# Will this change to a Trainium2 kernel pass its check?

The kernel runs 3 model parts in a row (llama1b, internvit, internlm) on the 8 cores of one Trainium2 chip. It is written with Tile and Bass and kept as a source tree under src/, which a build step joins into one file. The check builds it, runs it in the instruction-level simulator with the race detector on, and compares the outputs with a reference. The source before the change passes.

## The change

~~~diff
--- a/src/common/banks.py
+++ b/src/common/banks.py
@@ -13,4 +13,9 @@
         lane.wait(*(b.free if isinstance(b.free, list) else [b.free]))
         b.free = "held"
         return b
+    def row(self, n):
+        if self.n % 8 + n > 8:
+            self.n += -self.n % 8
+        at = self.n % 8
+        return self.tensor[:, at : at + n, :].rearrange("p b n -> p (b n)")
 
--- a/src/common/config.py
+++ b/src/common/config.py
@@ -13,6 +13,6 @@
     mix: str
     mixT: str
     small: str
-    top: int
+    reads: int
     inv: int
 
--- a/src/common/softmax.py
+++ b/src/common/softmax.py
@@ -1,42 +1,35 @@
 from src.common.names import AF, AXIS, OP
-def groups(c, t):
-    n = 128 * (t + 1 if c.causal else c.tiles)
-    main, out = min(n, 512), []
-    for lo, hi in ((0, main), (main, n)):
-        if hi > lo:
-            per = min(512 // (hi - lo), c.heads)
-            out += [(list(range(h, h + per)), lo, hi) for h in range(0, c.heads, per)]
-    return out, n
 def scores(e, c, t, ready):
     nc, a, pe = e.nc, e.arena, e.pe
     q, k = getattr(a, c.q), getattr(a, c.k)
-    e.at[c.tag + "scores", t] = []
+    n = 128 * (t + 1 if c.causal else c.tiles)
+    per = min(c.heads, max(1, c.reads // n))
+    flat, banks = e.banks.row(-(-c.heads * n // 512)), []
+    e.at[c.tag + "scores", t] = todo = []
     pe.wait(*ready)
-    banks, n = groups(c, t)
-    for hs, lo, hi in banks:
-        b, w = e.banks.next(pe), hi - lo
-        masked = c.causal and hi == n
-        for i, h in enumerate(hs):
-            o = b.f[:, i * w : (i + 1) * w]
-            ins = nc.tensor.matmul(out=o, lhsT=q[:, h, 128 * t : 128 * t + 128], rhs=k[:, h % k.shape[1], lo:hi], start=True, stop=not masked)
+    for h in range(c.heads):
+        at, end = h * n, h * n + n
+        while at < end:
+            if at // 512 == len(banks):
+                banks.append(e.banks.next(pe))
+            w = min(end - at, 512 - at % 512)
+            o, masked = banks[-1].f[:, at % 512 : at % 512 + w], c.causal and at + w == end
+            ins = nc.tensor.matmul(out=o, lhsT=q[:, h, 128 * t : 128 * t + 128], rhs=k[:, h % k.shape[1], at - h * n : at - h * n + w], start=True, stop=not masked)
             if masked:
                 ins = nc.tensor.matmul(out=o[:, w - 128 : w], lhsT=a.ident[:], rhs=a.mask[:], start=False, stop=True)
-        e.at[c.tag + "scores", t].append((b, pe.mark(ins), hs, lo, w))
+            at += w
+        if h % per == per - 1:
+            h0 = h + 1 - per
+            todo.append((flat[:, h0 * n : end].rearrange("p (h n) -> p h n", n=n), slice(h0, h + 1), banks[h0 * n // 512 :], pe.mark(ins)))
 def maxima(e, c, t, free=()):
     nc, a, dve = e.nc, e.arena, e.dve
-    z, top = a.z[:, t % 2, 0 : c.heads, 64], getattr(a, c.small)[:, c.top + 2 * c.heads * (t % 2) :]
-    todo = e.at[c.tag + "scores", t]
-    split = todo[-1][3] > 0
+    z = a.z[:, t % 2, 0 : c.heads, 64]
     dve.wait(e.at.get((c.tag + "maxT", t - 2)), e.at.get((c.tag + "max", t - 2)), *free)
-    for b, m, hs, lo, w in todo:
+    for src, hs, banks, m in e.at[c.tag + "scores", t]:
         dve.wait(m)
-        at = (c.heads if lo else 0) + hs[0]
-        dst = top[:, at : at + len(hs)] if split else z[:, hs[0] : hs[-1] + 1]
-        b.free = dve.mark(nc.vector.tensor_reduce(out=dst, in_=b.f[:, 0 : len(hs) * w].rearrange("p (h n) -> p h n", n=w), axis=AXIS.X, op=OP.max, negate=True))
-    if split:
-        dve.wait(b.free)
-        dve.mark(nc.vector.tensor_tensor(out=z, in0=top[:, 0 : c.heads], in1=top[:, c.heads : 2 * c.heads], op=OP.min))
-    e.at[c.tag + "max", t] = dve.last()
+        e.at[c.tag + "max", t] = dve.mark(nc.vector.tensor_reduce(out=z[:, hs], in_=src, axis=AXIS.X, op=OP.max, negate=True))
+        for b in banks:
+            b.free = dve.last()
 def max_rows(e, c, t):
     nc, a, pe, act = e.nc, e.arena, e.pe, e.act
     b = e.banks.next(pe)
--- a/src/internvit/config.py
+++ b/src/internvit/config.py
@@ -1,6 +1,6 @@
 from src.common.config import Attention
 TILES, WIDTH = 5, 1024
-ATTENTION = Attention("2", 2, TILES, False, "ad", q="q2T", k="k2T", v="v2", p="p2T", mix="mix2", mixT="mix2T", small="small2", top=16, inv=24)
+ATTENTION = Attention("2", 2, TILES, False, "ad", q="q2T", k="k2T", v="v2", p="p2T", mix="mix2", mixT="mix2T", small="small2", reads=640, inv=24)
 HALVES = ((0, 2), (2, 5))
 HALF_ROWS = (slice(0, 48), slice(64, 112))
 
--- a/src/llama/config.py
+++ b/src/llama/config.py
@@ -1,4 +1,4 @@
 from src.common.config import Attention
 TILES, WIDTH = 6, 2048
-ATTENTION = Attention("1", 4, TILES, True, "adaa", q="qT", k="kT", v="v", p="pT", mix="mix", mixT="mixT", small="small", top=24, inv=16)
+ATTENTION = Attention("1", 4, TILES, True, "adaa", q="qT", k="kT", v="v", p="pT", mix="mix", mixT="mixT", small="small", reads=1024, inv=16)
 
~~~

## Review

The change adds Banks.row, a flat PSUM view across several banks, and reads scores through it. Question: how does Banks hold its tensor, what is self.n, and which waits does next make?

~~~text
$ cat -n src/common/banks.py | sed -n '1,30p'
1	from src.common.names import BF, F32
2	class Bank:
3	    def __init__(self, ap):
4	        self.f, self.b, self.free = ap, ap.bitcast(BF), None
5	class Banks:
6	    def __init__(self, nc):
7	        self.tensor = nc.alloc_psum_tensor("banks", [128, 8, 512], F32)
8	        self.ring, self.n = [Bank(self.tensor[:, i, :]) for i in range(8)], 0
9	    def next(self, lane):
10	        b = self.ring[self.n % 8]
11	        assert b.free != "held", f"bank {self.n % 8} is taken again before its reader is known"
12	        self.n += 1
13	        lane.wait(*(b.free if isinstance(b.free, list) else [b.free]))
14	        b.free = "held"
15	        return b
~~~

The score and softmax code lies in a file beside the banks file. Question: in which order do the matmuls and reductions run?

~~~text
$ cat -n src/common/softmax.py | sed -n '1,80p'
1	from src.common.names import AF, AXIS, OP
2	def groups(c, t):
3	    n = 128 * (t + 1 if c.causal else c.tiles)
4	    main, out = min(n, 512), []
5	    for lo, hi in ((0, main), (main, n)):
6	        if hi > lo:
7	            per = min(512 // (hi - lo), c.heads)
8	            out += [(list(range(h, h + per)), lo, hi) for h in range(0, c.heads, per)]
9	    return out, n
10	def scores(e, c, t, ready):
11	    nc, a, pe = e.nc, e.arena, e.pe
12	    q, k = getattr(a, c.q), getattr(a, c.k)
13	    e.at[c.tag + "scores", t] = []
14	    pe.wait(*ready)
15	    banks, n = groups(c, t)
16	    for hs, lo, hi in banks:
17	        b, w = e.banks.next(pe), hi - lo
18	        masked = c.causal and hi == n
19	        for i, h in enumerate(hs):
20	            o = b.f[:, i * w : (i + 1) * w]
21	            ins = nc.tensor.matmul(out=o, lhsT=q[:, h, 128 * t : 128 * t + 128], rhs=k[:, h % k.shape[1], lo:hi], start=True, stop=not masked)
22	            if masked:
23	                ins = nc.tensor.matmul(out=o[:, w - 128 : w], lhsT=a.ident[:], rhs=a.mask[:], start=False, stop=True)
24	        e.at[c.tag + "scores", t].append((b, pe.mark(ins), hs, lo, w))
25	def maxima(e, c, t, free=()):
26	    nc, a, dve = e.nc, e.arena, e.dve
27	    z, top = a.z[:, t % 2, 0 : c.heads, 64], getattr(a, c.small)[:, c.top + 2 * c.heads * (t % 2) :]
28	    todo = e.at[c.tag + "scores", t]
29	    split = todo[-1][3] > 0
30	    dve.wait(e.at.get((c.tag + "maxT", t - 2)), e.at.get((c.tag + "max", t - 2)), *free)
31	    for b, m, hs, lo, w in todo:
32	        dve.wait(m)
33	        at = (c.heads if lo else 0) + hs[0]
34	        dst = top[:, at : at + len(hs)] if split else z[:, hs[0] : hs[-1] + 1]
35	        b.free = dve.mark(nc.vector.tensor_reduce(out=dst, in_=b.f[:, 0 : len(hs) * w].rearrange("p (h n) -> p h n", n=w), axis=AXIS.X, op=OP.max, negate=True))
36	    if split:
37	        dve.wait(b.free)
38	        dve.mark(nc.vector.tensor_tensor(out=z, in0=top[:, 0 : c.heads], in1=top[:, c.heads : 2 * c.heads], op=OP.min))
39	    e.at[c.tag + "max", t] = dve.last()
40	def max_rows(e, c, t):
41	    nc, a, pe, act = e.nc, e.arena, e.pe, e.act
42	    b = e.banks.next(pe)
43	    pe.wait(e.at[c.tag + "max", t])
44	    for h in range(c.heads):
45	        ins = nc.tensor.transpose(out=b.b[0:65, 128 * h : 128 * h + 128], in_=a.z[:, t % 2, h, :], identity=a.ident[:])
46	    e.at[c.tag + "maxT", t] = pe.mark(ins)
47	    act.wait(e.at[c.tag + "maxT", t], e.at[c.tag + "max", t])
48	    row = getattr(a, c.q)[64:65, :, 128 * t : 128 * t + 128]
49	    b.free = e.at[c.tag + "row", t] = act.mark(nc.scalar.copy(out=row, in_=b.b[64:65, 0 : 128 * c.heads].rearrange("p (h n) -> p h n", h=c.heads)))
50	def weights(e, c, t, free=()):
51	    nc, a, pe, act = e.nc, e.arena, e.pe, e.act
52	    q, k, p = getattr(a, c.q), getattr(a, c.k), getattr(a, c.p)
53	    here, n, per = slice(128 * t, 128 * t + 128), t + 1 if c.causal else c.tiles, 4 // c.heads
54	    pe.wait(e.at[c.tag + "row", t])
55	    act.wait(e.at.get((c.tag + "values", t - 2)), *free)
56	    for r0 in range(0, n, per):
57	        b, rs = e.banks.next(pe), range(r0, min(r0 + per, n))
58	        for i, r in enumerate(rs):
59	            keys = slice(128 * r, 128 * r + 128)
60	            if k.shape[1] == 1:
61	                ins = nc.tensor.matmul(out=b.f[:], lhsT=k[:, 0, keys], rhs=q[:, :, here], start=True, stop=not c.causal or r < t)
62	                if c.causal and r == t:
63	                    ins = nc.tensor.matmul(out=b.f[:], lhsT=a.mask[:], rhs=a.ident[:].unsqueeze(1).broadcast_to([128, 4, 128]), start=False, stop=True)
64	            else:
65	                for h in range(c.heads):
66	                    at = 128 * (c.heads * i + h)
67	                    ins = nc.tensor.matmul(out=b.f[:, at : at + 128], lhsT=k[:, h, keys], rhs=q[:, h, here], start=True, stop=True)
68	        e.at[c.tag + "weights", t] = pe.mark(ins)
69	        act.wait(e.at[c.tag + "weights", t])
70	        src = b.f[:, 0 : 128 * c.heads * len(rs)].rearrange("p (r h n) -> p r h n", h=c.heads, n=128)
71	        b.free = e.at[c.tag + "exp", t] = act.mark(nc.scalar.activation(out=p[:, t % 2, rs.start : rs.stop], in_=src, func=AF.Exp, scale=0.125))
~~~

Banks.next waits for each bank's free marks; softmax.py lines 31 to 38 made one reduction per bank. Hazards: reads across banks, PE writing a bank under a DVE read, lost marks. Question: where do scores, maxima, max_rows and weights appear?

~~~text
$ grep -rnE 'scores|maxima|max_rows|weights\(|c\.small|small2?\b|\btop\b|groups\(c' src
src/llama/config.py:3:ATTENTION = Attention("1", 4, TILES, True, "adaa", q="qT", k="kT", v="v", p="pT", mix="mix", mixT="mixT", small="small", top=24, inv=16)
src/llama/front.py:9:    x, ss = e.stream.tensor(("x", t))[:, 0:WIDTH], a.small[:, t : t + 1]
src/llama/front.py:12:    e.at["rs", t] = inv_sqrt(e, a.small[:, 8 + t : 9 + t], ss, 1.0 / WIDTH, e.at["squared", t])
src/llama/front.py:51:    rs = a.small[:, 8 + t : 9 + t]
src/llama/attention.py:5:def scores(e, t):
src/llama/attention.py:6:    softmax.scores(e, C, t, [e.at["heads", t], e.at["mask"], e.at["pads"]])
src/llama/attention.py:7:def maxima(e, t):
src/llama/attention.py:8:    softmax.maxima(e, C, t)
src/llama/attention.py:9:def max_rows(e, t):
src/llama/attention.py:10:    softmax.max_rows(e, C, t)
src/llama/attention.py:11:def weights(e, t):
src/llama/attention.py:12:    softmax.weights(e, C, t)
src/llama/middle.py:25:    sq = a.small[rw, 40:44]
src/llama/middle.py:38:    total = dve.mark(nc.vector.tensor_reduce(out=a.small[rw, 44:45], in_=sq, axis=AXIS.X, op=OP.add))
src/llama/middle.py:39:    e.at["rs1", half] = inv_sqrt(e, a.small[rw, 45:46], a.small[rw, 44:45], 1.0 / WIDTH, total, rw)
src/llama/middle.py:42:    e.at["normed1", half] = over_rms(e, e.arena.x1, e.arena.xn, e.arena.small[rw, 45:46], rw, 640, e.at["rs1", half], [e.at.get(("columns", half - 1))])
src/internvit/config.py:3:ATTENTION = Attention("2", 2, TILES, False, "ad", q="q2T", k="k2T", v="v2", p="p2T", mix="mix2", mixT="mix2T", small="small2", top=16, inv=24)
src/internvit/up.py:5:def weights(e):
src/internvit/up.py:16:    a, w = e.arena, weights(e)
src/internvit/attention.py:4:def scores(e, u):
src/internvit/attention.py:5:    softmax.scores(e, C, u, [m for i in (0, 1) for u0 in (0, 2) for m in e.at["qkv2", i, u0]])
src/internvit/attention.py:6:def maxima(e, u):
src/internvit/attention.py:7:    softmax.maxima(e, C, u, [e.at["1maxT", 5]])
src/internvit/attention.py:8:def max_rows(e, u):
src/internvit/attention.py:9:    softmax.max_rows(e, C, u)
src/internvit/attention.py:10:def weights(e, u):
src/internvit/attention.py:11:    softmax.weights(e, C, u, [e.at["l1", "sent"], e.at["l2", "sent"]])
src/schedule.py:44:            e.dve.mark(nc.vector.memset(e.arena.small2[:, 60:61], 0.0))
src/internlm/front.py:8:    ss, mean, rs = a.small2[R, 32:34], a.small2[R, 34:35], a.small2[R, 35:36]
src/common/mix.py:15:    inv = getattr(a, c.small)[:, at : at + c.heads].unsqueeze(2)
src/common/norm.py:9:    st, mv = a.small2[rw, 0:12].rearrange("p (a n) -> p a n", n=6), a.small2[rw, 12:14]
src/common/norm.py:10:    rs, shift = a.small2[rw, 14:15], a.small2[rw, 15:16]
src/common/config.py:15:    small: str
src/common/config.py:16:    top: int
src/common/places.py:13:    "small": (TOP + 2368, [128, 48], F32),
src/common/places.py:15:    "small2": (TOP + 112832, [128, 64], F32),
src/common/softmax.py:2:def groups(c, t):
src/common/softmax.py:10:def scores(e, c, t, ready):
src/common/softmax.py:13:    e.at[c.tag + "scores", t] = []
src/common/softmax.py:15:    banks, n = groups(c, t)
(64 lines in all)
~~~

The rules on PSUM banks decide whether a read may span two banks and whether a write beside a read is allowed. Question: what do the documents say of banks, of a read across banks and of a start flag's reach?

~~~text
$ grep -rnE '[Bb]ank' docs
(library or docs, not printed)
~~~

The same rules may be enforced by the library rather than written in the documents. Question: which library lines name a bank in PSUM?

~~~text
$ grep -rnE 'bank_|_bank|BANK|[Bb]anks? |2048|2KB|2 KB|2KiB' lib/concourse
(library or docs, not printed)
~~~

docs/trainium-docs/engines/06-advanced-details.md line 29 allows one instruction on TRN2 to read several banks, and lines 143 to 154 describe collisions and the start flag's reach, on TRN2 the bank of the output within the 32-partition quadrants written. The library grep pointed to lib/concourse/race_detector.pyi line 45. Question: what exactly does the detector count as a bank collision?

~~~text
$ cat -n lib/concourse/race_detector.pyi | sed -n '1,80p'
(library or docs, not printed)
~~~

race_detector.pyi lines 44 to 49 make unordered accesses of two engines to one bank and quadrant a race, even with disjoint bytes. Whether the check has the collision rule on is a separate matter from its existence. Question: which lines of the library name the collision error or an option that turns it off?

~~~text
$ grep -rnE '[Cc]ollision|[Cc]ollide' lib/concourse
(library or docs, not printed)
~~~

The collision grep showed no switch in lib/concourse. Question: where are mark, wait and last defined?

~~~text
$ grep -rnE 'def (mark|wait|last|emit|done|chain|inc)\b|class .*Lane|class ' src/common
src/common/config.py:3:class Attention:
src/common/arena.py:3:class Arena:
src/common/banks.py:2:class Bank:
src/common/banks.py:5:class Banks:
src/common/stream.py:2:class Stream:
src/common/lanes.py:1:class Lane:
src/common/lanes.py:4:    def mark(self, ins):
src/common/lanes.py:8:    def last(self):
src/common/lanes.py:12:    def wait(self, *marks):
src/common/lanes.py:19:class Gate:
src/common/env.py:7:class Env:
src/common/matmul.py:2:def chain(e, out, pairs, start=True, stop=True):
src/common/exchange.py:2:class Exchange:
~~~

The detector counts unordered accesses of two engines in one bank and quadrant even without byte overlap, so the order between DVE reads and PE writes in one bank decides. The schedule file is read for the sequence of the stages. Question: where does it take the order of the steps from?

~~~text
$ cat -n src/schedule.py | sed -n '1,80p'
1	from concourse import mybir
2	from src import orders, steps
3	from src.common import consts, rank0, vectors, warm
4	from src.common.env import Env
5	from src.common.names import BF
6	from src.common.sections import section
7	from src.internlm import plan as lm_plan
8	from src.internvit import plan as iv_plan
9	from src.llama import plan, rotary
10	FIRST_LOADS = 13
11	def start(e):
12	    loads = [*plan.loads(e.ins), *iv_plan.loads(e.ins), *lm_plan.loads(e.ins)]
13	    e.stream.want(*loads[:FIRST_LOADS])
14	    vectors.load_gains(e, ["llama1b_g_a"], e.nc.scalar)
15	    warm.start(e, 12)
16	    rotary.load(e, 0)
17	    e.nc.scalar.preload_act_table_set(steps.EXP)
18	    rotary.load(e, 1)
19	    consts.fill(e)
20	    rotary.load(e, 2)
21	    return loads[FIRST_LOADS:]
22	def in_flight(*parts):
23	    return [way + part for way in ("got_", "sent_") for part in parts]
24	def run(tc, ins, outs):
25	    e = Env(tc, ins, outs)
26	    nc = tc.nc
27	    e.y = rank0.buffers(nc, BF)
28	    queues = {mybir.EngineType.SP, mybir.EngineType.Activation}
29	    with tc.manual_schedule(engines=queues):
30	        with section(e, "main", ["load32", "load33", "load34"]):
31	            held = start(e)
32	            pid = nc.sync.partition_id()
33	            steps.run_early(e, orders.ATTENTION1 + " " + orders.HIDDEN, pid, held)
34	            steps.run_late(e, orders.HAND_OVER)
35	            steps.run_late(e, orders.LAYER2)
36	        rank0.store(e, nc.sync, pid, "y0", (1, 6))
37	        with section(e, "layer2", ["load36", *in_flight("y1a", "y1b")]):
38	            steps.run_late(e, orders.LAYER2B)
39	        rank0.store(e, nc.sync, pid, "y0", (0, 6), rank0.RIGHT)
40	        rank0.store(e, nc.sync, pid, "y0", (0, 1))
41	        rank0.store(e, nc.sync, pid, "y1a")
42	        rank0.store(e, nc.sync, pid, "y1b")
43	        with section(e, "layer3", in_flight("y2a", "y2b")):
44	            e.dve.mark(nc.vector.memset(e.arena.small2[:, 60:61], 0.0))
45	            steps.run_late(e, orders.LAYER3)
46	        for side in range(2):
47	            rank0.store_side(e, nc.sync, pid, side)
~~~

src/schedule.py lines 33, 34, 35, 38 and 45 take their order from orders and steps, and Lane lies in src/common/lanes.py. Question: what does the orders file hold for ATTENTION1 and LAYER2?

~~~text
$ grep -rnE . src/orders.py
1:ATTENTION1 = """
2:    f0 F0 q0 f1 F1 k0 R0 Q1 h0 H0 R1 F2 f2 F3 f3 S0 h1 Q2 D0 H1 F4 f4 M0 R2 Q3 h2 H2 S1 S2 D1 T0 M1 Q4 R3 D2 h3 H3 V0 M2 T1 X0 S3 D3 V1
3:    T2 R4 W0 X1 V2 W1 X2 F5 f5 W2 h4 q5 H4 M3 k5 S4 R5 D4 T3 h5 V3 H5 M4 X3 A0 E0 w3 W3 B0 T4 S5 D5 V4 M5 X4 T5 W4 V5 X5 W5"""
4:HIDDEN = "G0 G1 G2 A1 E1 G3 g4 B1 u4 G5 G6 G7 I0 I1 I2 I3 I4 I5 I6 I7"
5:HAND_OVER = "L1 L2 L3 L4 L5 a0 n0 R0 p0 r2 a1 n1 r3 r4 p1 b0"
6:LAYER2 = "r5 Q0 R3 Q1 v0 S0 D0 S1 S2"
7:LAYER2B = """
8:    M0 D1 T0 M1 D2 S3 T1 D3 S4 M2 D4 V0 M3 T2 V1 T3 X0 V2 M4 W0 X1 V3 T4 X2 W1 X3 V4 W2 X4
9:    W3 W4 Y0 Y1 r8 N0 r9 r10 P0 N1 r11 P1 r12 U0 r13 G0 b1 U1 Z0 y0 U2 U3 z0 Y2 b2 G1 G2 G3 G4 K0 Z1 b3 K1 Z2 b4 K2"""
10:LAYER3 = "K3 J0 J1 O0 b5 O1 b6"
~~~

The order names need their step meanings. Question: which step letter stands for scores, maxima and max_rows?

~~~text
$ cat -n src/steps.py | sed -n '1,80p'
1	from src.common import consts, rank0, vectors, warm
2	from src.internlm import down as lm_down
3	from src.internlm import front as lm_front
4	from src.internlm import tail as lm_tail
5	from src.internlm import up as lm_up
6	from src.internvit import attention as iv_attention
7	from src.internvit import down as iv_down
8	from src.internvit import fold as iv_fold
9	from src.internvit import front as iv_front
10	from src.internvit import middle as iv_middle
11	from src.internvit import project as iv_project
12	from src.internvit import tail as iv_tail
13	from src.internvit import up as iv_up
14	from src.llama import attention, front, hidden, middle, rotary, tail
15	EARLY = {
16	    "F": front.columns, "f": front.factors, "Q": front.project, "q": front.queries, "k": front.keys_values, "R": rotary.products,
17	    "h": rotary.sums, "H": rotary.heads, "S": attention.scores, "D": attention.maxima,
18	    "M": attention.max_rows, "T": attention.weights, "V": attention.values, "X": attention.columns, "W": attention.output,
19	    "A": middle.residual, "E": middle.scale, "B": middle.spread, "G": lambda e, j: hidden.run(e, 0, j), "I": lambda e, j: hidden.run(e, 1, j),
20	    "g": lambda e, j: hidden.gate(e, 0, j), "u": lambda e, j: hidden.up(e, 0, j), "w": warm.keep,
21	}
22	LATE = {
23	    "L": tail.left, "a": tail.sum_left, "n": iv_front.norm, "p": iv_front.spread, "R": lambda e, i: (tail.right(e, 2 * i), tail.right(e, 2 * i + 1)), "r": tail.right, "Y": tail.sum_right,
24	    "Q": iv_project.run, "v": iv_project.value_rows, "S": iv_attention.scores, "D": iv_attention.maxima, "M": iv_attention.max_rows,
25	    "T": iv_attention.weights, "V": iv_attention.values, "X": iv_attention.columns, "W": iv_attention.output,
26	    "N": iv_middle.norm, "P": iv_middle.spread, "U": iv_up.run, "G": iv_down.run, "Z": iv_tail.run,
27	    "b": rank0.part, "w": warm.keep, "y": lm_front.norm, "z": lm_front.spread, "K": lm_up.run, "J": lm_down.run, "O": lm_tail.run,
28	}
29	EXP, GELU, SILU = "natural_log_exp_and_others", "gelu_apprx_tanh_and_others", "silu_and_others"
30	def after_early(e, step, pid, held):
31	    if step == "F0":
32	        for t in (3, 4, 5):
33	            rotary.load(e, t)
34	    elif step == "k0":
35	        consts.picker(e)
36	    elif step == "F3":
37	        vectors.load_biases(e)
38	        vectors.load_gains(e, [n for n in vectors.GAINS if n != "llama1b_g_a"], e.nc.sync)
39	    elif step == "Q2":
40	        consts.bias_rows(e)
41	    elif step == "W0":
42	        middle.own(e, pid)
43	        vectors.turn_biases(e)
44	    if step == "B0":
45	        attention.send(e, 3)
46	    if step in ("B0", "B1"):
47	        now = held[:4] if step == "B0" else held[4:]
48	        e.sp.wait(e.at["h" + step[1], "got"])
49	        e.stream.want(*now)
50	    elif step == "W5":
51	        through = [lane.last() for lane in (e.pe, e.act, e.dve, e.pool)]
52	        e.stream.join(12, *through)
53	        e.stream.join(13, *through)
54	    elif step == "I0":
55	        tail.clear(e)
56	        iv_fold.run(e, 0, [e.at["columns", 1]])
57	    elif step == "I4":
58	        iv_fold.run(e, 1, [e.at["fold", 0]])
59	    elif step == "I7":
60	        e.at["hTB free"] = e.pe.last()
61	        e.nc.scalar.preload_act_table_set(EXP)
62	SENDS = {
63	    "L2": lambda e: tail.send_left(e, 0), "L4": lambda e: tail.send_left(e, 1), "L5": lambda e: tail.send_left(e, 2),
64	    "b0": lambda e: tail.send_right(e, 0, 2), "r7": lambda e: tail.send_right(e, 2, 4), "P0": lambda e: tail.send_right(e, 4, 5),
65	    "W0": lambda e: iv_attention.send(e, 0, 1), "W2": lambda e: iv_attention.send(e, 1, 3), "W4": lambda e: iv_attention.send(e, 3, 5),
66	    "G0": lambda e: (iv_down.send(e, 0, 1), tail.send_right(e, 5, 7)), "G2": lambda e: iv_down.send(e, 1, 3), "G4": lambda e: iv_down.send(e, 3, 5),
67	}
68	TABLES = {"N1": GELU, "U3": SILU}
69	def after_late(e, step):
70	    halves = {"R": f"r{2 * int(step[1:]) + 1}"}.get(step[0], step)
71	    if halves in SENDS:
72	        SENDS[halves](e)
73	    if step in TABLES:
74	        e.nc.scalar.preload_act_table_set(TABLES[step])
75	    if step == "r10":
76	        e.exchange.credit("part2 free", [e.arena.h3Tb[:]], [e.at[o, "sent"] for o in ("o20", "o21", "o23")])
77	    if step == "L2":
78	        iv_front.ones(e)
79	        iv_fold.biases(e)
80	    elif step == "p1":
~~~

Lane is defined in src/common/lanes.py. Question: does a wait on a mark cover exactly the marked instruction and those before it on that engine, or more?

~~~text
$ cat -n src/common/lanes.py | sed -n '1,50p'
1	class Lane:
2	    def __init__(self, tc, eng, name):
3	        self.eng, self.name, self.sem, self.count, self.seen = eng, name, tc.alloc_semaphore(name), 0, {}
4	    def mark(self, ins):
5	        ins.then_inc(self.sem, 1)
6	        self.count += 1
7	        return self.sem, self.count
8	    def last(self):
9	        return self.sem, self.count
10	    def settle(self):
11	        self.wait(self.last())
12	    def wait(self, *marks):
13	        for m in marks:
14	            if m is not None and self.seen.get(m[0].num, 0) < m[1]:
15	                self.eng.wait_ge(*m)
16	                self.seen[m[0].num] = m[1]
17	    def copy(self, out, in_):
18	        return (self.eng.copy if self.name == "act" else self.eng.tensor_copy)(out=out, in_=in_)
19	class Gate:
20	    def __init__(self, tc, name, tensors):
21	        self.name, self.sem, self.count, self.tensors = name, tc.alloc_semaphore(name), 0, tensors
22	    def raise_by(self, n):
23	        self.count += n
24	        return self.sem, self.count
~~~

lanes.py lines 4 to 16 make a wait reach only the marked count, and orders.py puts S5 directly before D5, where no step lies between; bank 1 of that row is shared by heads 0 and 1. Question: does the check report the unordered pair in one bank?

## Verdict

1. The change packs all heads' scores across bank boundaries and marks each read group inside the loop over heads, so one bank can belong to two groups. Before, softmax.py lines 16 to 24 marked a bank after its last matmul, and line 32 made the DVE wait for that mark.
2. Llama t = 5: n = 768, reads = 1024, so per = 1. Head 0 spans columns 0 to 768, banks 0 and 1 of the row. Head 1 spans 768 to 1536 and begins in the second half of bank 1.
3. D5 waits for head 0's mark and reads banks 0 and 1, while PE may still write head 1 into bank 1. Lane.wait (lanes.py 12 to 16) reaches only that count. orders.py line 3 puts D5 directly after S5, so the DVE gets no wait on a later PE mark before that read. The PE's next waits are for other banks. The same sharing occurs at t = 2 and 4 and in internvit (n = 640, reads = 640).
4. race_detector.pyi 44 to 49: two engines in one bank and quadrant unordered is a RaceCondition, reads included, byte overlap irrelevant. This weighs most and should fire.
5. Lost marks: b.free takes the later DVE mark, which covers the earlier read.
6. Read across banks: 06-advanced-details.md line 29 allows it. Still open: whether the simulator accepts the wide read.

Forecast: data race.

## The check

~~~text
tile_stack_llama1b_internvit_internlm.py: 50 modules, 1481 lines
E   concourse.bass_interp.WorkerRaceCondition: Worker process crashed during simulation: 1 (exit code 1), 2 (exit code 1), 3 (exit code 1), 4 (exit code 1), 5 (exit code 1), 6 (exit code 1), 7 (exit code 1), 8 (exit code 1)
E   Worker 1 raised bass_rust.PsumBankConflict: PSUM bank conflict (core 0): DVE READ(banks) and the earlier PE WRITE(banks) both use PSUM bank 1, partitions 0-31, and nothing orders them: the earlier instruction is PE instruction #255 and engine DVE is only synchronized with PE instructions through #254. Two engines may not access one 2048-byte PSUM bank within the same 32-partition quadrant at the same time, reads included and whether or not their bytes overlap (here partitions 0-127 on PE and 0-127 on DVE): the bank is one single-ported RAM per partition and the hardware does not arbitrate. On trn2 the NEFF runs to completion and NRT reports TRAINIUM_NC_ERROR_TYPE_PSUM_COLLISION (NRT_EXEC_COMPLETED_WITH_ERR, code 1004), a colliding read can return corrupted data and a colliding Activation or DVE write is mostly dropped; measured for every pairing of a PE write, an Activation read or write and a DVE read or write in one block, clean across quadrants and across banks. Order the two with a semaphore wait, or put them on different banks. (neuron-cc's scheduler fences such pairs, in a 
E   Prior Instruction I-676 :  PE Matmult out=[dt.float32@banks_set+768:[[4096, 128], [1, 256]]] in=[dt.bfloat16@timed_kernel/qkT_143_set+3072:[[3840, 128], [1, 256]], dt.bfloat16@timed_kernel/qkT_143_set+1792:[[3840, 128], [1, 128]]] start_tensor_calc=True stop_tensor_calc=True tile_size=(128, 128) tile_position=(0, 0)  layer=timed_kernel
E   Current Instruction I-742 : DVE TensorReduce wait:S[pe]>=22 out=[dt.bfloat16@timed_kernel/z_114_set+64:[[520, 128], [65, 2]]] in=[dt.float32@banks_set:[[4096, 128], [384, 2], [1, 384]]] op=AluOpType.max axis=AxisListType.X negate=True  update:S[dve]++1 layer=timed_kernel
E   Prior WRITE AP: PhysicalAccessPattern(ap=[[4096, 128], [1, 256]], offset=768, dtype=dt.float32, dynamic_ap_info=None, memref='banks', memsetref='banks_set', shape_register=None, bass_ap=None)
E   Current READ AP: PhysicalAccessPattern(ap=[[4096, 128], [384, 2], [1, 384]], offset=0, dtype=dt.float32, dynamic_ap_info=None, memref='banks', memsetref='banks_set', shape_register=None, bass_ap=None)
E   Prior Instruction Traceback:
E     File "test_sim_stack_llama1b_internvit_internlm.py", line 1161, in test_tile_stack_llama1b_internvit_internlm
E       _rtest()
E     File "test_sim_stack_llama1b_internvit_internlm.py", line 867, in test_tile_stack_llama1b_internvit_internlm
E       _ret = tile_stack_llama1b_internvit_internlm_kernel(tc, ins, outs)
E     File "src/main.py:6, in tile_stack_llama1b_internvit_internlm_kernel
E       schedule__run(tc, ins, outs)
E     File "src/schedule.py:33, in schedule__run
E       steps__run_early(e, orders__ATTENTION1 + " " + orders__HIDDEN, pid, held)
E     File "src/steps.py:95, in steps__run_early
E       steps__EARLY[step[0]](e, int(step[1]))
E     File "src/llama/attention.py:6, in llama_attention__scores
E       common_softmax__scores(e, llama_config__ATTENTION, t, [e.at["heads", t], e.at["mask"], e.at["pads"]])
E     File "src/common/softmax.py:17, in common_softmax__scores
E       ins = nc.tensor.matmul(out=o, lhsT=q[:, h, 128 * t : 128 * t + 128], rhs=k[:, h % k.shape[1], at - h * n : at - h * n + w], start=True, stop=not masked)
E   Current Instruction Traceback:
E     File "test_sim_stack_llama1b_internvit_internlm.py", line 1161, in test_tile_stack_llama1b_internvit_internlm
E       _rtest()
E     File "test_sim_stack_llama1b_internvit_internlm.py", line 867, in test_tile_stack_llama1b_internvit_internlm
E       _ret = tile_stack_llama1b_internvit_internlm_kernel(tc, ins, outs)
E     File "src/main.py:6, in tile_stack_llama1b_internvit_internlm_kernel
E       schedule__run(tc, ins, outs)
E     File "src/schedule.py:33, in schedule__run
E       steps__run_early(e, orders__ATTENTION1 + " " + orders__HIDDEN, pid, held)
E     File "src/steps.py:95, in steps__run_early
E       steps__EARLY[step[0]](e, int(step[1]))
E     File "src/llama/attention.py:8, in llama_attention__maxima
E       common_softmax__maxima(e, llama_config__ATTENTION, t)
E     File "src/common/softmax.py:30, in common_softmax__maxima
E       e.at[c.tag + "max", t] = dve.mark(nc.vector.tensor_reduce(out=z[:, hs], in_=src, axis=common_names__AXIS.X, op=common_names__OP.max, negate=True))
E   (The other workers' errors are in this exception's `raised`, and on stderr.)
1 failed
~~~

## Finding the cause

The check reports the unordered pair: a DVE read of columns 0 to 767 waits for pe count 22, while PE instruction 255 writes columns 768 to 1023; both touch bank 1. This run asks whether one mark for each filled bank, awaited by the read that ends in that bank, orders such pairs without narrowing the reads.

PsumBankConflict on PSUM bank 1: TensorReduce I-742 reads two rows of 384 columns (0 to 767) after S[pe] >= 22, and Matmult I-676 writes columns 768 to 1023. The row width 384 is llama's t = 2, with per = 1024 // 384 = 2. In the changed scores, a group is marked right after its last head, then the next head's first piece (256 columns, from 768) goes into the same bank 1, which ends at column 1023. Of the PE marks for this row, maxima waits for the group's mark before the read, so DVE is ordered with PE instructions through #254 and not with #255. Before the change each bank had one mark after its last matmul. The mark moved into the loop over heads, together with layouts that cross bank boundaries, set this off.

~~~diff
--- a/src/common/softmax.py
+++ b/src/common/softmax.py
@@ -18,15 +18,17 @@
             if masked:
                 ins = nc.tensor.matmul(out=o[:, w - 128 : w], lhsT=a.ident[:], rhs=a.mask[:], start=False, stop=True)
             at += w
+            if at % 512 == 0 or at == c.heads * n:
+                banks[-1].full = pe.mark(ins)
         if h % per == per - 1:
             h0 = h + 1 - per
-            todo.append((flat[:, h0 * n : end].rearrange("p (h n) -> p h n", n=n), slice(h0, h + 1), banks[h0 * n // 512 :], pe.mark(ins)))
+            todo.append((flat[:, h0 * n : end].rearrange("p (h n) -> p h n", n=n), slice(h0, h + 1), banks[h0 * n // 512 :]))
 def maxima(e, c, t, free=()):
     nc, a, dve = e.nc, e.arena, e.dve
     z = a.z[:, t % 2, 0 : c.heads, 64]
     dve.wait(e.at.get((c.tag + "maxT", t - 2)), e.at.get((c.tag + "max", t - 2)), *free)
-    for src, hs, banks, m in e.at[c.tag + "scores", t]:
-        dve.wait(m)
+    for src, hs, banks in e.at[c.tag + "scores", t]:
+        dve.wait(banks[-1].full)
         e.at[c.tag + "max", t] = dve.mark(nc.vector.tensor_reduce(out=z[:, hs], in_=src, axis=AXIS.X, op=OP.max, negate=True))
         for b in banks:
             b.free = dve.last()
~~~

The check likely passes. Each wide read waits until its last bank has received all of its matmuls; earlier banks fill sooner on the same PE queue. Reads keep their width, and the request order of banks stays unchanged, so no held bank is likely to appear.

~~~text
tile_stack_llama1b_internvit_internlm.py: 50 modules, 1483 lines
Relative error of output 0 in the simulator: 4.035e-03
Relative error of output 1 in the simulator: 5.367e-03
Relative error of output 2 in the simulator: 6.607e-03
1 passed
~~~

The fix was run again with one part left out at a time (lines of the changed kernel):
- src/common/softmax.py:21: needed; without it: E   AttributeError: 'common_banks__Bank' object has no attribute 'full'
- src/common/softmax.py:23: needed; without it: E   AssertionError: I-508: 2 semaphore updates (pe, pe) on one instruction; bass accepts 1. The compiler would reject pe. Put pe on a later instruction.
- src/common/softmax.py:28: needed; without it: E   ValueError: not enough values to unpack (expected 4, got 3)

## Why

In the changed src/common/softmax.py, scores marked each group of heads after its last matmul, while the next head's first piece could go into the same bank of the tensor banks. For rows of 384 columns, the DVE TensorReduce in maxima read columns 0 to 767 after S[pe] >= 22, and PE instruction #255 wrote columns 768 to 1023. Both use PSUM bank 1, DVE was synchronized with PE only through #254, and the run raised PsumBankConflict. With a mark after the last matmul into each bank, and each read waiting for the mark of its last bank, the check passed.

In these runs, score reads ordered after the last score matmul into every bank they touched passed, and a read that waited only for its own columns, with a later score matmul still to come in one of its banks, failed.

Read before the verdict: src/common/banks.py:1-30, src/common/softmax.py:1-80, lib/concourse/race_detector.pyi:1-80, src/schedule.py:1-80, src/steps.py:1-80, src/common/lanes.py:1-50.
